# Will this change to a Trainium2 kernel pass its check?

The kernel runs 3 model parts in a row (ast, owsm, falcon3) on the 8 cores of one Trainium2 chip. It is written with Tile and Bass and kept as a source tree under src/, which a build step joins into one file. The check builds it, runs it in the instruction-level simulator with the race detector on, and compares the outputs with a reference. The source before the change passes.

## The change

~~~diff
--- a/src/ast/attend.py
+++ b/src/ast/attend.py
@@ -23,8 +23,7 @@
         done.append(s.dve.step(nc.vector.tensor_tensor(out, mixed, root, ALU.mult)))
         return done[-1]
     values = project.Values(s, l, relayed)
-    values.part(0)
-    Pipeline(s, tiles, lambda t: t % 2 == 1, part, finish).run({1: lambda: values.part(1), 2: lambda: values.part(2), 3: values.ready})
+    Pipeline(s, tiles, lambda t: t % 2 == 1, part, finish).run({0: lambda: values.part(0), 1: lambda: values.part(1), 2: lambda: values.part(2), 3: values.ready})
     arrived, free = s.exchange.scatter(f"scatter_a{l}", got(a), sent(a), "R p s b t -> s p b (R t)", [done[-1]])
     s.free.give("send", free)
     return arrived
--- a/src/ast/config.py
+++ b/src/ast/config.py
@@ -1,8 +1,8 @@
 LAYERS, D, KT, FF = 2, 768, 6, 3072
 Q, HALF = 320, 40
 Q_TILES = ((0, 107), (107, 107), (214, 106))
-LOADS = [("a0up5", "a1oB"), ("a1down3", "out1")]
-EXCHANGES = ["gather_a0a", "gather_a0b", "scatter_a0", "gather_a1a", "gather_a1b", "scatter_a1", "y0"]
+LOADS = [("a0down1", "a1up2"), ("a1down5", "out1")]
+EXCHANGES = ["scatter_a0", "gather_a1a", "gather_a1b", "scatter_a1", "y0"]
 TURN_BANKS, OUT_BANKS, BACK_BANKS, UP_BANKS, BIAS_BANK, WARM_BANK = (4, 5), (0, 1), (4, 5), (2, 3, 6, 7), 7, 6
 WARM_NORM, WARM_GATHER, WARM_SCATTER, WARM_FEED = 10, (5, 9), 6, 5
 
--- /dev/null
+++ b/src/ast/first.py
@@ -0,0 +1,116 @@
+import concourse.bass as bass
+from concourse import mybir
+from src.ast import project
+from src.ast.config import BIAS_BANK, D, HALF, KT, Q
+from src.common import norm, warm
+from src.common.arena import C, P
+from src.common.order import Loads
+ALU, ACT = mybir.AluOpType, mybir.ActivationFunctionType
+GROUPS = ((0, 1), (2, 3), (4,))
+CORES = ((0, 3), (3, 6), (6, 8))
+BANKS = ((1, 5), (6, 7), (6, 7))
+BLOCKS = ((192, 0, 0, 2), (320, 128, 4, 3))
+ROOT, SHIFT = 10, 15
+def load(s):
+    x, marks = s.ins["ast_x"][:, :].rearrange("(i p) f -> p i f", p=P), []
+    for lo, hi in ((0, 1), (1, 3), (3, 5)):
+        loads = Loads(s.tc, f"x{lo}")
+        loads.start(s.nc.sync.dma_start(out=s.a["xall"][:, lo:hi], in_=x[:, lo:hi]))
+        marks += [loads.all()] * (hi - lo)
+    return marks
+class First:
+    def __init__(self, s, landed):
+        self.s, self.nc, self.landed = s, s.nc, landed
+        self.root, self.centred, self.turned, self.ready = {}, {}, {}, {}
+        self.half = bass.ds((s.core(s.pe) % 2) * HALF, HALF)
+    def col(self, at, n=1):
+        return self.s.a["stats"][:, at:at + n]
+    def stats(self, i):
+        s, nc, v, act = self.s, self.nc, self.s.dve, self.s.act
+        v.wait(self.landed[i])
+        for h in range(2):
+            mark = v.step(nc.vector.bn_stats(s.a["small"][:, 12 * i + 6 * h:12 * i + 6 * h + 6], s.a["xall"][:, i, 384 * h:384 * h + 384]))
+        v.wait(mark)
+        act.wait(v.step(nc.vector.bn_aggr(self.col(2 * i, 2), s.a["small"][:, 12 * i:12 * i + 12])))
+        act.wait(act.step(nc.scalar.activation(self.col(ROOT + i), self.col(2 * i + 1), ACT.Ln, bias=self.col(norm.EPS))))
+        self.root[i] = act.step(nc.scalar.activation(self.col(ROOT + i), self.col(ROOT + i), ACT.Exp, scale=-0.5))
+    def centre(self, i):
+        s, nc, v, act, out, x = self.s, self.nc, self.s.dve, self.s.act, self.s.a["xhats"][:, i], self.s.a["xall"][:, i]
+        v.wait(self.root[i])
+        if i % 4 == 0:
+            self.centred[i] = v.step(nc.vector.tensor_scalar(out, x, self.col(2 * i), self.col(ROOT + i), ALU.subtract, ALU.mult))
+        else:
+            act.wait(v.step(nc.vector.tensor_scalar(self.col(SHIFT + i), self.col(2 * i), self.col(ROOT + i), -1.0, ALU.mult, ALU.mult)))
+            self.centred[i] = act.step(nc.scalar.activation(out, x, ACT.Identity, bias=self.col(SHIFT + i), scale=self.col(ROOT + i)))
+    def place(self, g, k):
+        n = 128 * len(GROUPS[g])
+        return BANKS[g][k // 3], self.s.a.bank_bf(BANKS[g][k // 3], 1024)[:, n * (k % 3):n * (k % 3) + n]
+    def turn(self, g, j):
+        s = self.s
+        s.pe.wait(self.centred[GROUPS[g][j]])
+        if j == 0:
+            s.free.take(s.pe, of=BANKS[g])
+        for k in range(KT):
+            mm = self.nc.tensor.transpose(self.place(g, k)[1][:, 128 * j:128 * j + 128], s.a["xhats"][:, GROUPS[g][j], 128 * k:128 * k + 128], s.a["ident"][:])
+        self.turned[g] = s.pe.step(mm)
+    def gains(self, g):
+        s, nc, t = self.s, self.nc, 128 * GROUPS[g][0]
+        for k in range(KT):
+            (b, ps), gain, bias = self.place(g, k), s.cols[0].col("a0g_a", k), s.cols[0].col("a0b_a", k)
+            line, out = (s.act, s.dve)[k // 3], s.a["hallk"][:, k, t:t + 128 * len(GROUPS[g])]
+            line.wait(self.turned[g], s.cols[0].ready)
+            if line is s.dve:
+                self.ready[g, k] = line.step(nc.vector.tensor_scalar(out, ps, gain, bias, ALU.mult, ALU.add))
+            else:
+                self.ready[g, k] = line.step(nc.scalar.activation(out, ps, ACT.Identity, bias=bias, scale=gain))
+            s.free.give(b, self.ready[g, k])
+    def keys_and_queries(self, g, tiles=range(KT), blocks=BLOCKS):
+        s, a, pe, w = self.s, self.s.a, self.s.pe, self.s.stream.get("a0qkv")
+        t, n, (c0, c1) = 128 * GROUPS[g][0], 128 * len(GROUPS[g]), CORES[g]
+        for k in tiles:
+            pe.wait(self.ready[g, k])
+            queries = a["hallk"][:, k, :].rearrange("p (c t) -> p c t", c=C)[:, c0:c1, self.half]
+            for klo, qlo, kb, qb in blocks:
+                if k == 0 and g != 1:
+                    s.free.take(pe, of=[kb + g // 2, *([] if g else [qb])])
+                out = a.bank(kb + t // 512, 512)[:, t % 512:t % 512 + n]
+                self.nc.tensor.matmul(out, w[:, k, klo:klo + 128], a["hallk"][:, k, t:t + n], start=k == 0 and g != 1, stop=k == KT - 1, skip_group_check=True)
+                mm = self.nc.tensor.matmul(a.bank(qb, Q)[:, HALF * c0:HALF * c1], w[:, k, qlo:qlo + 128], queries, start=k == 0 and g == 0, stop=k == KT - 1, skip_group_check=True)
+        return pe.step(mm)
+def run(s, landed, meanwhile):
+    f = First(s, landed)
+    s.pe.wait(landed[0])
+    warm.keep(s, 0, 6, s.a["xall"][:, 0])
+    for i in (0, 1):
+        f.stats(i)
+    s.cols[0].turn(s.ident, BIAS_BANK)
+    for i in (0, 1):
+        f.centre(i)
+        f.turn(0, i)
+    f.stats(2)
+    f.gains(0)
+    f.stats(3)
+    for i in (2, 3):
+        f.centre(i)
+    f.keys_and_queries(0)
+    for line in (s.dve, s.act):
+        line.wait(s.filled)
+    biases, row = project.biases(s, 0)
+    for j in (0, 1):
+        f.turn(1, j)
+    f.stats(4)
+    f.gains(1)
+    f.centre(4)
+    f.keys_and_queries(1, range(3))
+    f.turn(2, 0)
+    f.keys_and_queries(1, range(3, KT))
+    f.gains(2)
+    meanwhile()
+    marks = []
+    for block in range(2):
+        done = f.keys_and_queries(2, blocks=BLOCKS[block:block + 1])
+        kb = BLOCKS[block][2]
+        keys = s.a.psum[:, kb:kb + 2, :].rearrange("p b f -> p (b f)")[:, 0:640].rearrange("p (i c) -> p i c", i=1)
+        marks.append(project.evacuate(s, block, keys, (done, done), biases))
+    return marks, [row]
+
--- a/src/ast/layer.py
+++ b/src/ast/layer.py
@@ -1,12 +1,15 @@
-from src.ast import attend, feed, norm, output, project
+from src.ast import attend, feed, first, norm, output, project
 from src.ast.config import LOADS
 def run(s, l, x, halves, others, each):
-    got = norm.attention(s, l, x, halves)
-    others[0]()
-    folded, biases = project.prepare(s, l)
-    s.stream.allow(LOADS[l][0], s.pe.last())
-    ready = project.keys_and_queries(s, l, got, folded, biases)
-    arrived = attend.run(s, l, ready, project.relay(s, got))
+    if l == 0:
+        ready, relayed = first.run(s, halves, others[0])
+    else:
+        got = norm.attention(s, l, x, halves)
+        others[0]()
+        folded, biases = project.prepare(s, l)
+        s.stream.allow(LOADS[l][0], s.pe.last())
+        ready, relayed = project.keys_and_queries(s, l, got, folded, biases), project.relay(s, got)
+    arrived = attend.run(s, l, ready, relayed)
     s.stream.allow(LOADS[l][1], s.exchange.left(f"scatter_a{l}"))
     others[1]()
     out = output.run(s, l, arrived)
--- a/src/ast/project.py
+++ b/src/ast/project.py
@@ -7,12 +7,15 @@
 QA, QB, KA, KB = range(4)
 COLUMNS = {QA: ("q", 0), QB: ("q", 128), KA: ("k", 0), KB: ("k", 128)}
 PART = {"q": 0, "k": 192, "v": 384}
+def biases(s, l):
+    _, columns = fold.bias_columns(s, BIAS_BANK, 0, [(f"a{l}b_{n}", lo, [], []) for n, lo in COLUMNS.values()], [s.qrows.ready()])
+    return columns, fold.value_row(s, BIAS_BANK, f"a{l}b_v", 192, [], [])[1]
 def prepare(s, l):
     w = s.stream.get(f"a{l}qkv", s.pe, s.dve)
     norm_bias = [s.cols[0].col16(f"a{l}b_a", k) for k in range(KT)]
     columns = [(f"a{l}b_{n}", lo, [w[:, k, PART[n] + lo:PART[n] + lo + 128] for k in range(KT)], norm_bias) for n, lo in COLUMNS.values()]
     _, biases = fold.bias_columns(s, BIAS_BANK, 0, columns, [s.qrows.ready(), s.cols[0].ready])
-    used, row = fold.value_row(s, BIAS_BANK, f"a{l}b_v", [w[:, k, 384:576] for k in range(KT)], norm_bias)
+    used, row = fold.value_row(s, BIAS_BANK, f"a{l}b_v", 192, [w[:, k, 384:576] for k in range(KT)], norm_bias)
     s.pe.wait(row)
     return fold.gains(s, w, w, [s.cols[0].col(f"a{l}g_a", k) for k in range(KT)], [used]), biases
 def bias(s, c, rows=slice(0, 128)):
@@ -36,22 +39,21 @@
                 mm = nc.tensor.matmul(a.bank(b, Q), w[:, k, lo:lo + 128], rhs(k), start=k == 0, stop=k == KT - 1)
             if h:
                 done[b] = pe.step(mm)
-    marks = []
-    for block, c, kb, qb in ((0, KA, (0, 1), 2), (1, KB, (4, 5), 3)):
-        n = (128, 64)[block]
-        s.act.wait(done[kb[1]], biases)
-        out = a["kt"][0:n, block, :].rearrange("p (i c) -> p i c", i=2)
-        copied = s.act.step(nc.scalar.activation(out, a.bank(kb[0], Q, 2)[0:n], ACT.Identity, bias=bias(s, c, slice(0, n))))
-        for b in kb:
-            s.free.give(b, copied)
-        s.dve.wait(done[qb], biases)
-        for h in range(2 - block):
-            rows = slice(64 * h, 64 * h + 64)
-            out = a["qt"][rows, block, Q * h:Q * h + Q]
-            mark = s.dve.step(nc.vector.tensor_scalar(out, a.bank(qb, Q)[rows], bias(s, (QA, QB)[block], rows), 0.125, ALU.add, ALU.mult))
-        marks.append((copied, mark))
-        s.free.give(qb, mark)
-    return marks
+    return [evacuate(s, i, a.bank(4 * i, Q, 2), (done[4 * i + 1], done[2 + i]), biases) for i in range(2)]
+def evacuate(s, block, keys, done, biases):
+    nc, a, n, (kb, qb) = s.nc, s.a, (128, 64)[block], ((0, 2), (4, 3))[block]
+    s.act.wait(done[0], biases)
+    out = a["kt"][0:n, block, :].rearrange("p (i c) -> p i c", i=keys.shape[1])
+    copied = s.act.step(nc.scalar.activation(out, keys[0:n], ACT.Identity, bias=bias(s, (KA, KB)[block], slice(0, n))))
+    for b in (kb, kb + 1):
+        s.free.give(b, copied)
+    s.dve.wait(done[1], biases)
+    for h in range(2 - block):
+        rows = slice(64 * h, 64 * h + 64)
+        out = a["qt"][rows, block, Q * h:Q * h + Q]
+        mark = s.dve.step(nc.vector.tensor_scalar(out, a.bank(qb, Q)[rows], bias(s, (QA, QB)[block], rows), 0.125, ALU.add, ALU.mult))
+    s.free.give(qb, mark)
+    return copied, mark
 def relay(s, got):
     nc, a = s.nc, s.a
     for h in range(2):
@@ -59,14 +61,14 @@
         for i in range(2):
             src = a["hall"][:, 4 * i:4 * i + 4].rearrange("p c (k t) -> p k c t", k=KT)[:, 3 * h:3 * h + 3]
             mark = s.pool.step(nc.gpsimd.tensor_copy(a["hallk"][:, 3 * h:3 * h + 3].rearrange("p k (c t) -> p k c t", c=C)[:, :, 4 * i:4 * i + 4], src))
-    return mark
+    return [mark]
 class Values:
     def __init__(self, s, l, relayed):
         self.s, self.l, self.relayed, self.marks = s, l, relayed, []
     def part(self, i):
         s, nc, a, pe = self.s, self.s.nc, self.s.a, self.s.pe
         b, n, w = (6, 7, 6)[i], (2, 2, 1)[i], s.stream.get(f"a{self.l}qkv")
-        pe.wait(self.relayed)
+        pe.wait(*self.relayed)
         s.free.take(pe, of=[b])
         for j in range(n):
             t, out = 128 * (2 * i + j), a.bank(b, 384)[:, 192 * j:192 * j + 192]
--- a/src/common/arena.py
+++ b/src/common/arena.py
@@ -30,7 +30,7 @@
 OVER = [
     plan([("raw", [P, 2, P], F32)], FIXED["hidt"][0]), plan([("u32", [P, 1024], F32)], FIXED["hidt"][0]), plan([("biased", [P, 2, 640], F32)], FIXED["hidt"][0]),
     plan([("mixn", [P, 672], BF)], FIXED["send"][0]), plan([("toeplitz", [P, 2, 1152], BF)], OWSM["pair"][0]), plan([("hankel", [P, 2, 1152], BF)], OWSM["mtaps"][0] + 7680),
-    plan([("stage", [P, 3, P], BF)], OWSM["gated"][0]),
+    plan([("stage", [P, 3, P], BF)], OWSM["gated"][0]), plan([("xall", [P, 5, 768], BF)], OWSM["taps"][0]), plan([("xhats", [P, 5, 768], BF)], OWSM["mtaps"][0]),
     plan([("fall", [P, C, 8 * T], BF), ("fh", [P, 16, 96], BF), ("fsilu", [P, 2, 384], F32), ("fhid", [P, 8, 96], BF)], ATTEND["hallk"][0]),
     plan([("fpart", [P, 2048], BF), ("fgot", [P, C, 256], BF), ("fres", [P, 256], BF), ("ffin", [P, 256], BF), ("fout", [P, C, 256], BF)], OWSM["taps"][0]),
 ]
--- a/src/common/fold.py
+++ b/src/common/fold.py
@@ -6,7 +6,7 @@
     s.free.take(pe, of=[bank])
     ps = s.a.bank(bank, n)
     for i, (name, lo, tiles, norm_bias) in enumerate(columns):
-        nc.tensor.matmul(ps[:, i:i + 1], s.qrows.row(name, lo, 128), s.qrows.pick(name, 1), start=True, stop=False)
+        mm = nc.tensor.matmul(ps[:, i:i + 1], s.qrows.row(name, lo, 128), s.qrows.pick(name, 1), start=True, stop=not tiles)
         for k, w in enumerate(tiles):
             mm = nc.tensor.matmul(ps[:, i:i + 1], w, norm_bias[k], start=False, stop=k == len(tiles) - 1)
     used = pe.step(mm)
@@ -14,11 +14,11 @@
     done = s.dve.step(nc.vector.tensor_copy(s.a["biases"][:, at:at + n], ps))
     s.free.give(bank, done)
     return used, done
-def value_row(s, bank, name, tiles, norm_bias):
-    nc, pe, n = s.nc, s.pe, tiles[0].shape[-1]
+def value_row(s, bank, name, n, tiles, norm_bias):
+    nc, pe = s.nc, s.pe
     s.free.take(pe, of=[bank])
     ps = s.a.bank(bank, n)
-    nc.tensor.matmul(ps, s.qrows.pick(name, 128), s.qrows.row(name, 0, n), start=True, stop=False)
+    mm = nc.tensor.matmul(ps, s.qrows.pick(name, 128), s.qrows.row(name, 0, n), start=True, stop=not tiles)
     for k, w in enumerate(tiles):
         mm = nc.tensor.matmul(ps, norm_bias[k].broadcast_to([128, 128]), w, start=False, stop=k == len(tiles) - 1)
     used = pe.step(mm)
--- a/src/common/setup.py
+++ b/src/common/setup.py
@@ -1,5 +1,8 @@
+from src.ast import config as ast_config
+from src.ast import first
 from src.ast import plan as ast_plan
 from src.common import consts, norm
+import concourse.bass as bass
 from src.common.arena import T
 from src.common.order import Loads
 from src.common.vectors import Columns, Rows
@@ -7,26 +10,29 @@
 from src.owsm import plan as owsm_plan
 def begin(s):
     nc, a, ins = s.nc, s.a, s.ins
-    x = Loads(s.tc, "x")
-    x.start(nc.sync.dma_start(out=a["y_bf"][0:T, 0:768], in_=ins["ast_x"][:, :]))
-    s.stream.allow("a0qkv")
+    landed = first.load(s)
     s.table("natural_log_exp")
     for c, eps in ((norm.EPS, 1e-5), (norm.EPS6, 1e-6)):
         s.act.wait(s.dve.step(nc.vector.memset(a["stats"][:, c:c + 1], eps)))
     s.ident = consts.identity(s)
+    s.core(s.pe)
     s.pe.wait(s.ident)
     s.cols = [Columns(s, s.act, 0, ast_plan.columns(ins), ast_plan.BIAS16)]
     s.qrows = Rows(s, "qrows", s.sp, ast_plan.projection_rows(ins) + owsm_plan.projection_rows(ins), consts.fill(s, s.dve, "qrows"))
-    s.rows = Rows(s, "rows", s.sp, ast_plan.rows(ins) + owsm_plan.rows(ins), consts.fill(s, s.pool, "rows"))
-    return x.all()
+    s.stream.allow("a0qkv")
+    zeroed = consts.fill(s, s.pool, "rows")
+    s.filled = [consts.fill(s, s.pool, n) for n in ("qt", "kt", "send", "vrow")][-1]
+    s.rows = Rows(s, "rows", s.sp, ast_plan.rows(ins) + owsm_plan.rows(ins), zeroed)
+    s.stream.allow(ast_config.LOADS[0][0])
+    return landed
 def rest(s):
     nc, a, ins = s.nc, s.a, s.ins
-    s.act.step(nc.scalar.copy(a["x"][0:T, 0:768], a["y_bf"][0:T, 0:768]))
-    s.cols[0].turn(s.ident, 0)
-    s.dve.wait(*[consts.fill(s, s.pool, n) for n in ("qt", "kt", "send", "vrow")][-1:])
-    s.act.wait(s.pool.last())
+    x = Loads(s.tc, "own")
+    x.start(nc.sync.dma_start(out=a["y_bf"][0:T, 0:768], in_=ins["ast_x"][bass.ds(s.core(s.sp) * T, T), :]))
+    s.pool.wait(x.all())
+    s.own = s.pool.step(nc.gpsimd.tensor_copy(a["x"][0:T, 0:768], a["y_bf"][0:T, 0:768]))
+    s.free.give("y_bf", s.own)
     s.flip = consts.flip(s)
-    for line in (s.pe, s.pool, s.sp):
-        s.core(line)
-    s.cols += [Columns(s, s.act, 1, owsm_plan.columns(ins) + owsm_plan.taps(ins), owsm_plan.BIAS16, 16), Columns(s, s.act, 2, owsm_plan.merge_taps(ins) + falcon_plan.columns(ins))]
+    s.core(s.pool)
+    s.cols += [Columns(s, s.sp, 1, owsm_plan.columns(ins) + owsm_plan.taps(ins), owsm_plan.BIAS16, 16), Columns(s, s.sp, 2, owsm_plan.merge_taps(ins) + falcon_plan.columns(ins))]
 
--- a/src/common/warm.py
+++ b/src/common/warm.py
@@ -1,7 +1,8 @@
-def keep(s, bank, n):
+def keep(s, bank, n, rows=None):
     s.free.take(s.pe, of=[bank])
-    s.pe.wait(s.qrows.ready())
-    rows = s.a["qrows"]
+    if rows is None:
+        s.pe.wait(s.qrows.ready())
+        rows = s.a["qrows"]
     for _ in range(n):
         mm = s.nc.tensor.matmul(s.a.bank(bank, 512), rows[:, 0:128], rows[:, 0:512], start=True, stop=True)
     s.pe.step(mm)
--- a/src/main.py
+++ b/src/main.py
@@ -1,7 +1,7 @@
 from src import schedule
 ALL, QUAD = ("core_a", "core_b", "hbm"), ("core_a", "core_b")
 def input_shard_spec():
-    spec = {"ast_x": (ALL, None), "owsm_pos_bias": (ALL, None)}
+    spec = {"owsm_pos_bias": (ALL, None)}
     for n in "qkv":
         spec |= {f"ast_w_{n}": (None, None, QUAD), f"ast_b_{n}": (None, QUAD), f"owsm_w_{n}": (None, ALL), f"owsm_b_{n}": (ALL,)}
     return spec | {"falcon3_w_gate": (None, ALL), "falcon3_w_up": (None, ALL), "falcon3_w_down": (ALL, None)}
--- a/src/owsm/project.py
+++ b/src/owsm/project.py
@@ -8,7 +8,7 @@
     nc, v, w = s.nc, s.dve, s.stream.get("oqkv", s.pe, s.dve)
     norm_bias = [s.cols[1].col16("b_a", k) for k in range(KT)]
     _, biases = fold.bias_columns(s, BIAS_BANK, 0, [(f"b_{n}", 0, [w[:, i, k, :] for k in range(KT)], norm_bias) for i, n in enumerate("qk")], [])
-    used, row = fold.value_row(s, BIAS_BANK, "b_v", [w[:, V, k, :] for k in range(KT)], norm_bias)
+    used, row = fold.value_row(s, BIAS_BANK, "b_v", 128, [w[:, V, k, :] for k in range(KT)], norm_bias)
     s.pe.wait(row)
     by_tile = w[:].rearrange("p n k f -> p k n f")
     v.wait(fold.gains(s, by_tile, by_tile, [s.cols[1].col("g_a", k) for k in range(KT)], [used]))
--- a/src/schedule.py
+++ b/src/schedule.py
@@ -35,10 +35,10 @@
         s = self.s
         s.nc.sync.dma_start(out=out[:, :], in_=self.rows[:, :], max_dma_last_dim=512, cond=s.core(s.sp) == 0)
 def ast(s):
-    x, loaded = s.a["y_bf"], setup.begin(s)
-    halves = [(loaded, ast_norm.stats(s, x)(b, loaded)) for b in range(2)]
+    x, halves = s.a["x"], setup.begin(s)
     clean, made, hankel = [], [], []
     def columns():
+        s.dve.wait(s.own)
         for i, c in enumerate(s.cols[1:]):
             c.turn(s.ident, ast_config.TURN_BANKS[i])
         clean.append(edges.clear(s))
@@ -55,7 +55,6 @@
         others = [bias if l else first, nothing if l else columns, lambda: diagonals(l)]
         each = owsm_norm.stats(s) if l == ast_config.LAYERS - 1 else ast_norm.stats(s, s.a["x"])
         halves = ast_layer.run(s, l, x, halves, others, each)
-        x = s.a["x"]
     return halves, made[-1], clean[0]
 def run(tc, ins, outs):
     s = State(tc, ins, outs)
~~~

## Review

The change places xall at the offset of taps and xhats at the offset of mtaps, so the memory plan decides first. Which tiles lie at those offsets in src/common/arena.py, with what sizes, and which overlays share them?

~~~text
$ cat -n src/common/arena.py | sed -n '1,80p'
1	from concourse import mybir
2	BF, F32 = mybir.dt.bfloat16, mybir.dt.float32
3	BASE, END = 16512, 229344
4	P, T, C = 128, 80, 8
5	def size(shape, dtype):
6	    n = 1
7	    for d in shape[1:]:
8	        n *= d
9	    return -(-n * (2 if dtype == BF else 4) // 32) * 32
10	def plan(entries, at):
11	    out = {}
12	    for name, shape, dtype in entries:
13	        out[name] = (at, shape, dtype)
14	        at += size(shape, dtype)
15	    return out, at
16	FIXED, AT = plan([
17	    ("ident", [P, P], BF), ("flip", [P, P], BF), ("cols", [P, 384], F32), ("cols16", [P, 32], BF), ("rows", [P, 1024], BF), ("qrows", [P, 640], BF),
18	    ("stats", [P, 64], F32), ("small", [P, 64], F32), ("roots", [P, 16], BF), ("rootb", [P, 2, 320], BF), ("biases", [P, 16], F32), ("x", [P, 1024], F32), ("y_bf", [P, 1024], BF),
19	    ("xhat", [P, 1024], BF), ("xmine", [P, 8 * T], BF), ("hmine", [P, 8, T], BF), ("yt", [P, 8, T], BF), ("hall", [P, C, 6 * T], BF), ("send", [P, 672], BF),
20	    ("recv", [P, C * 84], BF), ("vrow", [P, 192], BF), ("hidt", [P, 24, T], BF), ("spare", [P, 640], BF),
21	], BASE)
22	ATTEND, ATTEND_END = plan([
23	    ("hallk", [P, 6, C * T], BF), ("qt", [P, 2, 640], BF), ("kt", [P, 2, 640], BF), ("v", [P, 5, 192], BF), ("prob", [P, 3, 640], BF), ("probt", [P, 2, 5, P], BF),
24	], AT)
25	OWSM, OWSM_END = plan([
26	    ("hloc", [P, 8, T], BF), ("aext", [P, 8, 82], BF), ("uext", [P, 8, 86], BF), ("edge", [P, 2, 40], BF), ("edges", [P, 10, 2, 40], BF),
27	    ("valid", [P, 96], BF), ("pick", [P, 2, 96], BF), ("gated", [P, 8, 82], BF), ("pair", [P, 16, 82], BF), ("merged", [P, 16, T], BF),
28	    ("taps", [P, 40, P], BF), ("mtaps", [P, 48, P], BF),
29	], ATTEND_END)
30	OVER = [
31	    plan([("raw", [P, 2, P], F32)], FIXED["hidt"][0]), plan([("u32", [P, 1024], F32)], FIXED["hidt"][0]), plan([("biased", [P, 2, 640], F32)], FIXED["hidt"][0]),
32	    plan([("mixn", [P, 672], BF)], FIXED["send"][0]), plan([("toeplitz", [P, 2, 1152], BF)], OWSM["pair"][0]), plan([("hankel", [P, 2, 1152], BF)], OWSM["mtaps"][0] + 7680),
33	    plan([("stage", [P, 3, P], BF)], OWSM["gated"][0]),
34	    plan([("fall", [P, C, 8 * T], BF), ("fh", [P, 16, 96], BF), ("fsilu", [P, 2, 384], F32), ("fhid", [P, 8, 96], BF)], ATTEND["hallk"][0]),
35	    plan([("fpart", [P, 2048], BF), ("fgot", [P, C, 256], BF), ("fres", [P, 256], BF), ("ffin", [P, 256], BF), ("fout", [P, C, 256], BF)], OWSM["taps"][0]),
36	]
37	RING = OWSM_END
38	PLAN = FIXED | ATTEND | OWSM
39	for over, _ in OVER:
40	    PLAN = PLAN | over
41	assert FIXED["hidt"][0] + size([P, 1280], F32) <= AT and OVER[-2][1] <= ATTEND_END and OVER[-1][1] <= OWSM_END
42	class Arena:
43	    def __init__(self, tc):
44	        self.nc = tc.nc
45	        self.slab = self.nc.alloc_sbuf_tensor("arena", [P, (END - self.nc.sbuf_base) // 2 - 64], BF)
46	        self.psum = self.nc.alloc_psum_tensor("banks", [P, 8, 512], F32)
47	        self.t = {name: self.nc.alloc_sbuf_tensor_at(name, shape, dtype, offset=at) for name, (at, shape, dtype) in PLAN.items()}
48	        self.touched = {}
49	    def __getitem__(self, name):
50	        return self.touch(self.t[name])
51	    def touch(self, tensor):
52	        return self.touched.setdefault(tensor.name, tensor)
53	    def bank(self, b, width, n=1):
54	        return self.psum[:, b:b + n, 0:width] if n > 1 else self.psum[:, b, 0:width]
55	    def bank_bf(self, b, width):
56	        return self.psum[:, b, 0:width // 2].bitcast(BF)
~~~

The plan answers: taps holds 40 x 128 x 2 = 10240 bytes, so xall with 5 x 768 x 2 = 7680 fits inside; xhats ends at mtaps + 7680, exactly where hankel begins. Writers of taps and mtaps in the schedule matter next. In which order does src/schedule.py start setup, the column turns and edges?

~~~text
$ cat -n src/schedule.py | sed -n '1,80p'
1	from src.ast import config as ast_config
2	from src.ast import layer as ast_layer
3	from src.ast import norm as ast_norm
4	from src.ast import plan as ast_plan
5	from src.common import setup
6	from src.common.arena import BF, T
7	from src.common.exchange import CORES, Exchange
8	from src.common.section import section
9	from src.common.state import State
10	from src.common.stream import Stream
11	from src.falcon3 import config as falcon_config
12	from src.falcon3 import down, hidden
13	from src.falcon3 import norm as falcon_norm
14	from src.falcon3 import plan as falcon_plan
15	from src.owsm import config as owsm_config
16	from src.owsm import edges
17	from src.owsm import layer as owsm_layer
18	from src.owsm import norm as owsm_norm
19	from src.owsm import plan as owsm_plan
20	from src.owsm import positions
21	from src.owsm import taps
22	class Result:
23	    def __init__(self, s, name, width):
24	        self.s, self.name, self.width = s, name, width
25	        self.rows, self.home = s.nc.dram_tensor(name, [640, width], BF, addr_space="Shared"), s.tc.alloc_semaphore(name + "_home")
26	    def send(self, after):
27	        self.got, gone = self.s.exchange.gather(self.name, self.rows[:, :], self.s.a["y_bf"][0:T, 0:self.width], "R t d -> S (R t) d", after)
28	        self.s.free.give("y_bf", gone)
29	    def arrive(self):
30	        self.s.pool.wait(self.got)
31	        self.s.nc.gpsimd.drain().then_inc(self.home, 1)
32	    def done(self):
33	        return self.home, 1, [self.rows[:, :]]
34	    def store(self, out):
35	        s = self.s
36	        s.nc.sync.dma_start(out=out[:, :], in_=self.rows[:, :], max_dma_last_dim=512, cond=s.core(s.sp) == 0)
37	def ast(s):
38	    x, loaded = s.a["y_bf"], setup.begin(s)
39	    halves = [(loaded, ast_norm.stats(s, x)(b, loaded)) for b in range(2)]
40	    clean, made, hankel = [], [], []
41	    def columns():
42	        for i, c in enumerate(s.cols[1:]):
43	            c.turn(s.ident, ast_config.TURN_BANKS[i])
44	        clean.append(edges.clear(s))
45	    def first():
46	        setup.rest(s)
47	        hankel.append(positions.load(s))
48	    def diagonals(l):
49	        made.append(taps.build(s, l, ast_config.LAYERS))
50	    def bias():
51	        s.toeplitz = positions.flip(s, hankel[0])
52	    def nothing():
53	        pass
54	    for l in range(ast_config.LAYERS):
55	        others = [bias if l else first, nothing if l else columns, lambda: diagonals(l)]
56	        each = owsm_norm.stats(s) if l == ast_config.LAYERS - 1 else ast_norm.stats(s, s.a["x"])
57	        halves = ast_layer.run(s, l, x, halves, others, each)
58	        x = s.a["x"]
59	    return halves, made[-1], clean[0]
60	def run(tc, ins, outs):
61	    s = State(tc, ins, outs)
62	    nc, a = s.nc, s.a
63	    y0, y1 = Result(s, "y0", 768), Result(s, "y1", 1024)
64	    names = ast_config.EXCHANGES + owsm_config.EXCHANGES + falcon_config.EXCHANGES
65	    shared = [a[n][:] for n in ("hall", "recv", "edges", "fall", "fgot", "fout")] + [y0.rows[:, :], y1.rows[:, :]]
66	    with nc.allow_low_precision("bf16 matmul operands"), tc.collective(replica_groups=CORES, shared_outs=shared, sems=2 * len(names)) as handle:
67	        s.exchange = Exchange(s, handle, names)
68	        pieces = ast_plan.pieces(ins) + owsm_plan.pieces(ins) + falcon_plan.pieces(ins)
69	        s.stream = Stream(tc, s.sp, s.pe, a.touch, pieces)
70	        with section(s, "layers", [y0.done()]):
71	            halves, made, clean = ast(s)
72	            mark = owsm_layer.branches(s, *owsm_layer.attention(s, halves, clean, y0), made)
73	            got = falcon_norm.send(s, mark)
74	        y0.store(outs[0])
75	        with section(s, "falcon", [y1.done()]):
76	            hid = hidden.run(s, falcon_norm.gain(s, got), lambda mark: y1.send([mark]))
77	            res = down.residual(s, y1.rows, y1.got)
78	            y1.arrive()
79	            got = down.run(s, hid)
80	        y1.store(outs[1])
~~~

It answers: at layer 0, others[0] runs setup.rest and positions.load and others[1] turns the columns and clears the edges; others[2] builds a share of the taps at each layer. Open hazards: Columns groups 1 and 2 now load on the SP queue and may share staging with group 0; banks 0 to 7 overlap; xall bytes against taps; y_bf and x; Rows fills. Where do Columns and Rows stage, and who waits for that memory?

~~~text
$ cat -n src/common/vectors.py | sed -n '1,80p'
1	from src.common.arena import P
2	from src.common.order import Loads
3	class Rows:
4	    def __init__(self, s, tile, line, table, zeroed):
5	        self.s, self.name, self.where, self.loads = s, tile, {}, Loads(s.tc, tile)
6	        line.wait(zeroed)
7	        for r, names, n, src, at in table:
8	            for i, name in enumerate(names):
9	                self.where[name] = (r + i * n, at)
10	            self.loads.start(line.eng.dma_start(out=self.tile()[r:r + n * len(names), at:at + src.shape[-1]], in_=src))
11	    def tile(self):
12	        return self.s.a[self.name]
13	    def ready(self):
14	        return self.loads.all()
15	    def row(self, name, lo, n):
16	        at = self.where[name][1] + lo % 1024
17	        assert at + n <= self.tile().shape[-1]
18	        return self.tile()[:, at:at + n]
19	    def pick(self, name, n, lo=0):
20	        r = self.where[name][0] + lo // 1024
21	        one = self.s.a["ident"][:, r:r + 1]
22	        return one if n == 1 else one.broadcast_to([P, n])
23	class Columns:
24	    def __init__(self, s, line, block, table, also16=(), at16=0):
25	        self.s, self.where, self.block, self.loads, self.at16 = s, {}, block, Loads(s.tc, f"cols{block}"), at16
26	        self.rows = 0
27	        for names, src in table:
28	            k = src.shape[0]
29	            for i, name in enumerate(names):
30	                self.where[name] = 128 * block + self.rows + i * (k // len(names))
31	            self.loads.start(line.eng.dma_start(out=s.a["stage"][self.rows:self.rows + k, block, :], in_=src))
32	            self.rows += k
33	        assert self.rows <= P
34	        self.first16, self.n16 = (self.where[also16[0]], also16[1]) if also16 else (0, 0)
35	    def turn(self, ident, bank):
36	        s, n = self.s, self.rows
37	        out = s.a.bank_bf(bank, P)[:, 0:n]
38	        s.pe.wait(ident, self.loads.all())
39	        s.free.take(s.pe, of=[bank])
40	        s.dve.wait(s.pe.step(s.nc.tensor.transpose(out, s.a["stage"][0:n, self.block, :], s.a["ident"][0:n, 0:n])))
41	        at = slice(128 * self.block, 128 * self.block + n)
42	        self.ready = s.dve.step(s.nc.vector.tensor_copy(s.a["cols"][:, at], out))
43	        if self.n16:
44	            lo = self.first16 - 128 * self.block
45	            self.ready = s.dve.step(s.nc.vector.tensor_copy(s.a["cols16"][:, self.at16:self.at16 + self.n16], out[:, lo:lo + self.n16]))
46	        s.free.give(bank, self.ready)
47	    def col(self, name, k):
48	        at = self.where[name] + k
49	        return self.s.a["cols"][:, at:at + 1]
50	    def col16(self, name, k):
51	        at = self.where[name] + k - self.first16 + self.at16
52	        return self.s.a["cols16"][:, at:at + 1]
~~~

It answers: each Columns object stages in its own block of stage and turn waits for its loads; banks are taken from s.free. SP now carries x, qrows, the stream, rows, own x and later columns in one order. What does src/common/stream.py make SP wait for when allow extends to a0down1, and who releases the ring bytes?

~~~text
$ cat -n src/common/stream.py | sed -n '1,80p'
1	from src.common import arena
2	from src.common.order import Loads
3	LANES, SHORT = 3, 2048
4	class Piece:
5	    def __init__(self, name, shape, parts, late=False):
6	        self.name, self.shape, self.parts, self.late = name, shape, parts, late
7	        self.bytes = arena.size(shape, arena.BF)
8	def by_rows(name, src):
9	    k = src.shape[0] // 128
10	    return Piece(name, [128, k, src.shape[1]], [((slice(None), j), src[128 * j:128 * j + 128, :]) for j in range(k)])
11	class Stream:
12	    def __init__(self, tc, sp, pe, touch, pieces):
13	        self.nc, self.sp, self.pe, self.touch, self.pieces = tc.nc, sp, pe, touch, pieces
14	        self.lanes = [Loads(tc, f"lane{i}") for i in range(LANES)]
15	        self.index = {p.name: i for i, p in enumerate(pieces)}
16	        self.next, self.limit, self.gates, self.marks, self.used, self.tile, self.landed = 0, 0, {}, {}, [], {}, {}
17	        at, live = arena.RING, []
18	        for i, p in enumerate(pieces):
19	            if at + p.bytes > arena.END:
20	                at = arena.RING
21	            p.at, at = at, at + p.bytes
22	            p.need = max((j + 1 for j, q in live if q.at < p.at + p.bytes and p.at < q.at + q.bytes), default=0)
23	            live = [(j, q) for j, q in live if j >= p.need] + [(i, p)]
24	    def allow(self, last, *marks):
25	        self.gates[self.limit] = marks
26	        self.limit = self.index[last] + 1
27	        self.run()
28	    def run(self):
29	        while self.next < self.limit and self.pieces[self.next].need <= len(self.used):
30	            p, lane = self.pieces[self.next], self.lanes[self.next % LANES]
31	            self.sp.wait(lane.all(), *self.gates.pop(self.next, ()), *self.used[p.need - 1:p.need] if p.need else ())
32	            t = self.tile[p.name] = self.touch(self.nc.alloc_sbuf_tensor_at("w_" + p.name, p.shape, arena.BF, offset=p.at))
33	            for where, src in p.parts:
34	                lane.start(self.nc.sync.dma_start(out=t[where], in_=src, max_dma_last_dim=SHORT))
35	            self.landed[p.name] = lane.all()
36	            self.next += 1
37	    def get(self, name, *lines):
38	        for line in lines or (self.pe,):
39	            line.wait(self.landed[name])
40	        return self.touch(self.tile[name])
41	    def done(self, name, mark):
42	        last = self.index[name]
43	        for i in range(len(self.used), last + 1):
44	            if i == last or not self.pieces[i].late:
45	                self.marks.setdefault(i, mark)
46	        while len(self.used) in self.marks:
47	            self.used.append(max([self.marks[len(self.used)], *self.used[-1:]], key=lambda m: m[1]))
48	        self.run()
~~~

It answers: run issues a piece when its need is met by used, so SP waits on its lane, the gate marks and freed slots. How does src/common/exchange.py number its semaphores, and what do scatter and gather wait for before writing into other cores?

~~~text
$ cat -n src/common/exchange.py | sed -n '1,80p'
1	from src.common.order import Arrival
2	CORES = [list(range(8))]
3	class Exchange:
4	    def __init__(self, s, handle, names):
5	        self.s, self.cc = s, handle
6	        self.got = {n: Arrival(handle.sems[2 * i]) for i, n in enumerate(names)}
7	        self.sent = {n: Arrival(handle.sems[2 * i + 1]) for i, n in enumerate(names)}
8	    def _send(self, name, out, in_, after, how):
9	        nc, got, sent = self.s.nc, self.got[name], self.sent[name]
10	        self.s.pool.wait(*after)
11	        inc = self.cc.remote_dma_broadcast_einops(out, in_, remote_sem=got.handle, local_sem=sent.handle, **how)
12	        return got.add(inc), sent.add(nc.gpsimd.remote_dma_broadcast_local_sem_inc)
13	    def gather(self, name, out, in_, pattern, after):
14	        return self._send(name, out, in_, after, {"repeat": pattern})
15	    def scatter(self, name, out, in_, pattern, after):
16	        return self._send(name, out, in_, after, {"rearrange": pattern})
17	    def left(self, name):
18	        return self.sent[name], self.sent[name].n
19	    def settle(self):
20	        self.s.pool.wait(*[(e, e.n) for e in (*self.sent.values(), *self.got.values()) if e.n])
~~~

It answers: each exchange has its own pair of semaphores by name, and _send makes Pool wait for the given marks. Next come the bytes: xall under taps, xhats under mtaps, y_bf, small and the hallk tile. Which lines of src touch these tiles, take or give y_bf, load tables, or define the core number?

~~~text
$ grep -rnE 'y_bf|"(m?taps|small|x|send|stats)"|(EPS6?|EPS, EPS6) =|def core|\.table\(|\.core\(|def (take|give)' src
src/schedule.py:27:        self.got, gone = self.s.exchange.gather(self.name, self.rows[:, :], self.s.a["y_bf"][0:T, 0:self.width], "R t d -> S (R t) d", after)
src/schedule.py:28:        self.s.free.give("y_bf", gone)
src/schedule.py:36:        s.nc.sync.dma_start(out=out[:, :], in_=self.rows[:, :], max_dma_last_dim=512, cond=s.core(s.sp) == 0)
src/schedule.py:38:    x, loaded = s.a["y_bf"], setup.begin(s)
src/schedule.py:56:        each = owsm_norm.stats(s) if l == ast_config.LAYERS - 1 else ast_norm.stats(s, s.a["x"])
src/schedule.py:58:        x = s.a["x"]
src/common/tokens.py:21:        out = a["y_bf"] if last else a["x"]
src/common/tokens.py:23:            s.free.take(s.dve, of=["y_bf"])
src/common/tokens.py:44:            added = s.dve.step(nc.vector.tensor_tensor(out[0:T, c], a["x"][0:T, c], ps, ALU.add))
src/common/norm.py:4:MEAN, VAR, ROOT, EPS, EPS6 = 60, 61, 62, 63, 59
src/common/norm.py:6:    return s.a["stats"][0:T, c:c + n]
src/common/arena.py:18:    ("stats", [P, 64], F32), ("small", [P, 64], F32), ("roots", [P, 16], BF), ("rootb", [P, 2, 320], BF), ("biases", [P, 16], F32), ("x", [P, 1024], F32), ("y_bf", [P, 1024], BF),
src/common/arena.py:19:    ("xhat", [P, 1024], BF), ("xmine", [P, 8 * T], BF), ("hmine", [P, 8, T], BF), ("yt", [P, 8, T], BF), ("hall", [P, C, 6 * T], BF), ("send", [P, 672], BF),
src/common/arena.py:28:    ("taps", [P, 40, P], BF), ("mtaps", [P, 48, P], BF),
src/common/arena.py:32:    plan([("mixn", [P, 672], BF)], FIXED["send"][0]), plan([("toeplitz", [P, 2, 1152], BF)], OWSM["pair"][0]), plan([("hankel", [P, 2, 1152], BF)], OWSM["mtaps"][0] + 7680),
src/common/arena.py:35:    plan([("fpart", [P, 2048], BF), ("fgot", [P, C, 256], BF), ("fres", [P, 256], BF), ("ffin", [P, 256], BF), ("fout", [P, C, 256], BF)], OWSM["taps"][0]),
src/common/order.py:32:    def take(self, *lines, of):
src/common/order.py:37:    def give(self, name, *marks):
src/common/setup.py:10:    x = Loads(s.tc, "x")
src/common/setup.py:11:    x.start(nc.sync.dma_start(out=a["y_bf"][0:T, 0:768], in_=ins["ast_x"][:, :]))
src/common/setup.py:13:    s.table("natural_log_exp")
src/common/setup.py:15:        s.act.wait(s.dve.step(nc.vector.memset(a["stats"][:, c:c + 1], eps)))
src/common/setup.py:24:    s.act.step(nc.scalar.copy(a["x"][0:T, 0:768], a["y_bf"][0:T, 0:768]))
src/common/setup.py:26:    s.dve.wait(*[consts.fill(s, s.pool, n) for n in ("qt", "kt", "send", "vrow")][-1:])
src/common/setup.py:30:        s.core(line)
src/common/state.py:12:    def core(self, line):
src/common/attention.py:14:        return self.s.a["small"][0:n, 3 * t + kind:3 * t + kind + 1]
src/owsm/norm.py:7:    y = s.a["y_bf"][0:T]
src/owsm/norm.py:17:    y = a["y_bf"][0:T]
src/owsm/norm.py:41:    s.table("gelu_apprx_tanh")
src/owsm/norm.py:48:    s.pool.step(nc.gpsimd.tensor_copy(a["x"][0:T, 0:768], a["y_bf"][0:T, 0:768]))
src/owsm/norm.py:49:    return s.pool.step(nc.gpsimd.tensor_copy(a["x"][0:T, 768:1024], a["y_bf"][0:T, 0:256]))
src/owsm/edges.py:24:        slot = a["edges"][:, bass.ds(s.core(g) + near, 1), side, :]
src/owsm/mlp.py:8:    nc, a, x = s.nc, s.a, s.a["x"][0:T]
src/owsm/mlp.py:24:    s.table("silu")
src/owsm/mlp.py:41:    s.table("natural_log_exp")
src/owsm/project.py:18:    s.free.take(g, of=["send"])
src/owsm/unit.py:28:    s.table("natural_log_exp")
src/owsm/merge.py:19:                    mm = nc.tensor.matmul(out, a["mtaps"][:, MERGE_TAPS * f + j, :], a["pair"][:, f, j:j + T], start=False, stop=j == MERGE_TAPS - 1)
src/owsm/merge.py:27:    return tail(s, "merge", a["merged"], copied, [8 * h + k for h in ORDER for k in range(8)], lambda b, mark: norm.stat(s, b, a["x"][0:T, 512 * b:512 * b + 512], mark))
(53 lines in all)
~~~

It answers in part: the output was cut at 40 of 53 lines, so the list is incomplete; stats columns 59 to 63 hold EPS6, MEAN, VAR, ROOT and EPS, clear of First's 0 to 19; the tile small is shared with common/attention.py. Which banks does the Pipeline take for scores, and which steps take banks 6 and 7?

~~~text
$ cat -n src/common/attention.py | sed -n '1,80p'
1	from concourse import mybir
2	ALU, ACT, AX = mybir.AluOpType, mybir.ActivationFunctionType, mybir.AxisListType
3	SCORES, TURN, MIX = ((0, 1), (2, 3)), (4, 5), (6, 7)
4	class Tile:
5	    def __init__(self, q, k, v, nq, group, mix, root, ready, bias=None):
6	        self.q, self.k, self.v, self.nq, self.group, self.mix, self.root, self.ready, self.bias = q, k, v, nq, group, mix, root, ready, bias
7	class Pipeline:
8	    def __init__(self, s, tiles, on_dve, part, finish):
9	        self.on_dve, self.open = on_dve, []
10	        self.s, self.nc, self.tiles, self.part, self.finish = s, s.nc, tiles, part, finish
11	        self.top, self.exp, self.root, self.turned, self.copied, self.mixed = ([None] * len(tiles) for _ in range(6))
12	    def small(self, t, kind):
13	        n = self.tiles[t].nq
14	        return self.s.a["small"][0:n, 3 * t + kind:3 * t + kind + 1]
15	    def prob(self, t):
16	        return self.s.a["prob"][0:self.tiles[t].nq, t % 3]
17	    def scores(self, t):
18	        s, nc, x = self.s, self.nc, self.tiles[t]
19	        s.pe.wait(*x.ready)
20	        s.free.take(s.pe, of=SCORES[t % 2])
21	        out = s.a.bank(SCORES[t % 2][0], 320, 2)[0:x.nq]
22	        for i in range(2):
23	            mm = nc.tensor.matmul(out[:, i, :], x.q, x.k[:, 320 * i:320 * i + 320], start=True, stop=True)
24	        s.dve.wait(s.pe.step(mm), *([self.exp[t - 2]] if x.bias is not None and t >= 2 else []))
25	        if x.bias is None:
26	            src, sign = out, 1.0
27	            self.top[t] = s.dve.step(nc.vector.tensor_reduce(self.small(t, 0), out, AX.XY, ALU.max, negate=True))
28	        else:
29	            src, sign = s.a["biased"][0:x.nq, t % 2, :].rearrange("q (i r) -> q i r", i=2), -1.0
30	            bias = x.bias.rearrange("q (i r) -> q i r", i=2)
31	            self.top[t] = s.dve.step(nc.vector.tensor_tensor_reduce(src, out, bias, -1.0, 3.0e38, ALU.add, ALU.min, self.small(t, 0)))
32	        self.src = src, sign
33	    def weigh(self, t):
34	        s, nc, x, (src, sign) = self.s, self.nc, self.tiles[t], self.src
35	        s.act.wait(self.top[t], *([self.turned[t - 3]] if t >= 3 else []))
36	        self.exp[t] = s.act.step(nc.scalar.activation(self.prob(t).rearrange("q (i r) -> q i r", i=2), src, ACT.Exp, bias=self.small(t, 0), scale=sign, accum_out=self.small(t, 1)))
37	        for b in SCORES[t % 2]:
38	            s.free.give(b, self.exp[t] if x.bias is None else self.top[t])
39	    def turn(self, t):
40	        s, nc, n, b = self.s, self.nc, self.tiles[t].nq, TURN[t % 2]
41	        s.pe.wait(self.exp[t])
42	        s.free.take(s.pe, of=[b])
43	        out = s.a.bank_bf(b, 640).rearrange("p (j q) -> p j q", j=5)[:, :, 0:n]
44	        for j in range(5):
45	            mm = nc.tensor.transpose(out[:, j, :], self.prob(t)[:, 128 * j:128 * j + 128], s.a["ident"][0:n, 0:n])
46	        self.turned[t] = s.pe.step(mm)
47	        line = s.dve if self.on_dve(t) else s.act
48	        line.wait(self.turned[t], *([self.mixed[t - 2]] if t >= 2 else []))
49	        copy = nc.scalar.copy if line is s.act else nc.vector.tensor_copy
50	        self.copied[t] = line.step(copy(s.a["probt"][:, t % 2, :, 0:n], out))
51	        s.free.give(b, self.copied[t])
52	        s.dve.wait(self.exp[t])
53	        self.root[t] = s.dve.step(nc.vector.reciprocal(s.a["roots"][0:n, t:t + 1], self.small(t, 1)))
54	    def mix(self, t):
55	        s, nc, x = self.s, self.nc, self.tiles[t]
56	        banks = sorted({x.mix[0], x.root[0]})
57	        if t == 0 or self.tiles[t - 1].group != x.group:
58	            s.free.take(s.pe, of=banks)
59	        s.pe.wait(self.root[t])
60	        b, at = x.root
61	        mm = nc.tensor.matmul(s.a.bank(b, 512)[:, at:at + x.nq], s.a["roots"][0:x.nq, t:t + 1].broadcast_to([x.nq, 128]), s.a["ident"][0:x.nq, 0:x.nq], start=True, stop=True)
62	        rooted = s.pe.step(mm)
63	        s.pe.wait(self.copied[t])
64	        b, at = x.mix
65	        for j in range(5):
66	            mm = nc.tensor.matmul(s.a.bank(b, 512)[:, at:at + x.nq], x.v(j), s.a["probt"][:, t % 2, j, 0:x.nq], start=j == 0, stop=j == 4)
67	        self.mixed[t] = s.pe.step(mm)
68	        if t + 1 == len(self.tiles) or self.tiles[t + 1].group != x.group:
69	            self.open.append((x, self.mixed[t], rooted if len(banks) == 2 else self.mixed[t], banks))
70	    def close(self, x, mixed, rooted, banks):
71	        s, g = self.s, x.group
72	        rows, n = self.part(g)
73	        b, at = x.root
74	        root = s.a["rootb"][rows, g % 2, 0:n]
75	        s.act.wait(rooted)
76	        s.free.take(s.act, of=[("rootb", g % 2)])
77	        s.dve.wait(s.act.step(self.nc.scalar.copy(root, s.a.bank(b, 512)[rows, at + x.nq - n:at + x.nq])), mixed)
78	        done = self.finish(g, s.a.bank(x.mix[0], n)[rows], root)
79	        for name in (("rootb", g % 2), *banks):
80	            s.free.give(name, done)
~~~

It answers: scores takes banks 0 to 3, turn 4 and 5, mix 6 and 7, through s.free; lines 81 on, where run orders callback 0, were not shown. The largest open hazard is First's start=False writes into columns never started themselves (group 1, and the queries of group 2). Which docs lines state what start clears in a PSUM bank?

~~~text
$ grep -rnE 'start=(True|False)|start_tensor|has_written|pending.?zero|zero.?region|skip_group_check|accumulat.*(flag|bit|bank|group)' docs
(library or docs, not printed)
~~~

It answers, in docs/trainium-docs/memories/02-psum.md lines 105 to 160: on TRN2 a start clears the written bits of its whole bank in the 32-partition quadrants it writes, and a later unstarted matmul overwrites a column whose bit is still clear. First's disjoint columns after one start per bank fit this. Does run in src/common/attention.py call callback 0, and before what?

~~~text
$ cat -n src/common/attention.py | sed -n '79,125p'
79	        for name in (("rootb", g % 2), *banks):
80	            s.free.give(name, done)
81	    def run(self, hooks):
82	        n = len(self.tiles)
83	        for t in range(n + 3):
84	            if t < n:
85	                self.scores(t)
86	            while self.open:
87	                self.close(*self.open.pop())
88	            if 0 <= t - 2 < n:
89	                self.turn(t - 2)
90	            if t < n:
91	                self.weigh(t)
92	            if t in hooks:
93	                hooks[t]()
94	            if 0 <= t - 3 < n:
95	                self.mix(t - 3)
96	        self.close(*self.open.pop())
~~~

It answers: hooks[0] runs after scores(0) and weigh(0) and before the first mix at t = 3, so part(0) is issued. Still open: whether the simulator accepts keys and queries reopened with start=False after a stop. What does lib/concourse do with skip_group_check and closed groups?

~~~text
$ grep -rnE 'skip_group_check|open group|closed group|group.{0,30}(is|not|still|never|already) (open|closed|started|stopped)|pending group' lib/concourse
(library or docs, not printed)
~~~

It shows kernels/einsum.py line 739 passing the flag and the stub naming it, but not the check itself, so that acceptance stays likely rather than proven. Next are the counts. In src/common/order.py, how do step, wait, Loads, take and give behave, for names never given and for waits on marks from several engines?

~~~text
$ cat -n src/common/order.py | sed -n '1,80p'
1	class Line:
2	    def __init__(self, tc, eng, name):
3	        self.eng, self.sem, self.n, self.seen = eng, tc.alloc_semaphore(name), 0, {}
4	    def step(self, inst):
5	        inst.then_inc(self.sem, 1)
6	        self.n += 1
7	        return self, self.n
8	    def last(self):
9	        return self, self.n
10	    def wait(self, *marks):
11	        for by, n in marks:
12	            if n > self.seen.get(by, 0):
13	                self.eng.wait_ge(by.sem, n)
14	                self.seen[by] = n
15	class Loads:
16	    def __init__(self, tc, name):
17	        self.sem, self.n = tc.alloc_semaphore(name), 0
18	    def start(self, dma):
19	        dma.then_inc(self.sem, 16)
20	        self.n += 16
21	    def all(self):
22	        return self, self.n
23	class Arrival:
24	    def __init__(self, handle):
25	        self.handle, self.sem, self.n = handle, handle.sem, 0
26	    def add(self, n):
27	        self.n += n
28	        return self, self.n
29	class Credits:
30	    def __init__(self):
31	        self.users = {}
32	    def take(self, *lines, of):
33	        for name in of:
34	            marks = self.users.pop(name, ())
35	            for line in lines:
36	                line.wait(*marks)
37	    def give(self, name, *marks):
38	        self.users[name] = [*self.users.get(name, ()), *marks]
~~~

It answers: a mark is a counter (an engine's Line, a Loads or an Arrival) with a count, a wait is issued only if newer than seen, give adds marks, and a name never given yields no wait. Still open: the dynamic half slice, and who writes taps and mtaps over xall and xhats, and hankel right behind xhats. Which lines under src show those writers and the slices?

~~~text
$ grep -rnE '"(taps|mtaps|hankel|hallk)"\]|bass\.ds|HALF\b|self\.core|partition_id|def (core|build|load|flip|clear)\b|hankel|affine_select' src
src/schedule.py:40:    clean, made, hankel = [], [], []
src/schedule.py:47:        hankel.append(positions.load(s))
src/schedule.py:51:        s.toeplitz = positions.flip(s, hankel[0])
src/common/arena.py:32:    plan([("mixn", [P, 672], BF)], FIXED["send"][0]), plan([("toeplitz", [P, 2, 1152], BF)], OWSM["pair"][0]), plan([("hankel", [P, 2, 1152], BF)], OWSM["mtaps"][0] + 7680),
src/common/arena.py:34:    plan([("fall", [P, C, 8 * T], BF), ("fh", [P, 16, 96], BF), ("fsilu", [P, 2, 384], F32), ("fhid", [P, 8, 96], BF)], ATTEND["hallk"][0]),
src/common/arena.py:35:    plan([("fpart", [P, 2048], BF), ("fgot", [P, C, 256], BF), ("fres", [P, 256], BF), ("ffin", [P, 256], BF), ("fout", [P, C, 256], BF)], OWSM["taps"][0]),
src/common/state.py:12:    def core(self, line):
src/common/state.py:14:            self.pid[line] = line.eng.partition_id()
src/common/consts.py:7:    v.wait(g.step(nc.gpsimd.affine_select(out=a["raw"][:, 1, :], in_=a["raw"][:, 0, :], pattern=pattern, compare_op=ALU.is_equal, fill=0.0, base=base, channel_multiplier=1)))
src/common/consts.py:11:def flip(s):
src/owsm/edges.py:7:def clear(s):
src/owsm/edges.py:24:        slot = a["edges"][:, bass.ds(s.core(g) + near, 1), side, :]
src/owsm/project.py:16:def clear(s):
src/owsm/project.py:56:            mark = s.pool.step(nc.gpsimd.tensor_copy(a["hallk"][:, 3 * h:3 * h + 3].rearrange("p k (c t) -> p k c t", c=C)[:, :, 4 * i:4 * i + 4], src))
src/owsm/project.py:70:                mm = nc.tensor.matmul(out, a["hallk"][:, k, t:t + 128], w[:, V, k, :], start=False, stop=k == XT - 1)
src/owsm/merge.py:19:                    mm = nc.tensor.matmul(out, a["mtaps"][:, MERGE_TAPS * f + j, :], a["pair"][:, f, j:j + T], start=False, stop=j == MERGE_TAPS - 1)
src/owsm/taps.py:5:def build(s, part, parts):
src/owsm/local.py:14:                mm = nc.tensor.matmul(a.bank(b, 4 * WIN)[:, WIN * k:WIN * k + WIN], a["taps"][:, TAPS * (4 * i + k) + j, :], a["uext"][:, 4 * i + k, j:j + WIN], start=j == 0, stop=j == TAPS - 1)
src/owsm/positions.py:6:def load(s):
src/owsm/positions.py:10:        loads.start(s.nc.sync.dma_start(out=s.a["hankel"][:, h, :], in_=bass.AP(tensor=src.tensor, offset=src.offset, ap=[[1, P], [1, WIDTH]])))
src/owsm/positions.py:12:def flip(s, loads):
src/owsm/positions.py:18:        s.dve.wait(s.pe.step(nc.tensor.matmul(a.bank(b, PART), a["flip"][:], a["hankel"][:, h, at:at + PART], start=True, stop=True)))
src/ast/config.py:2:Q, HALF = 320, 40
src/ast/project.py:3:from src.ast.config import BIAS_BANK, HALF, KT, Q, WARM_BANK, WARM_GATHER
src/ast/project.py:24:    half = bass.ds((s.core(pe) % 2) * HALF, HALF)
src/ast/project.py:61:            mark = s.pool.step(nc.gpsimd.tensor_copy(a["hallk"][:, 3 * h:3 * h + 3].rearrange("p k (c t) -> p k c t", c=C)[:, :, 4 * i:4 * i + 4], src))
src/ast/project.py:75:                mm = nc.tensor.matmul(out, a["hallk"][:, k, t:t + 128], w[:, k, 384:576], start=False, stop=k == KT - 1)
src/build.py:158:def load(name):
src/falcon3/down.py:28:    loads.start(s.nc.sync.dma_start(out=s.a["fres"][0:N], in_=y1[FIRST:FIRST + N, bass.ds((s.core(s.sp) % 4) * 256, 256)]))
~~~

It answers: src/ast/project.py line 24 already builds the same half slice, and positions.py line 10 writes hankel by SP, starting where xhats ends. Of taps.py it shows line 5, the head of build, but not the writes in its body. What result does the check give, with that writer and the simulator's group rule weighed as likely safe?

## Verdict

1. The change drops both layer-0 gathers; each core normalizes 640 rows through xall and xhats and fills hallk itself.
2. Bytes: xall needs 7680 of the 10240 in taps; xhats ends at mtaps + 7680, where hankel starts (arena.py 28, 32). The writers in taps.build were not read. They run after attend; gains(2) puts DVE and ACT behind turned[2], hence behind every centre, and scatter_a0 puts Pool behind DVE (exchange.py 10).
3. PSUM, the heaviest risk: group 1 and the queries of group 2 write with start=False; group 2's keys start their own bank. The first matmul in each bank clears its bits, columns are disjoint, no other start hits those banks in between, and 02-psum.md lines 105-160 make the first write overwrite. The simulator's use of skip_group_check was not seen: open, likely accepted.
4. Banks 1, 5, 6, 7 pass through give and take (order.py 32-38). hooks[0] precedes the first mix (attention.py 83-95).
5. x: formerly an ACT copy; now Pool copies it and DVE waits for s.own before tokens.py 44.
6. The zero fills: DVE and ACT wait for s.filled before vrow, kt and qt.
7. Queues: waits name earlier marks, and stream.py 29 issues only pieces whose need is met, so no cycle appears. Columns loads are awaited in vectors.py 38. Exchange semaphores are separate per name.
8. The half slice matches project.py 24. No hazard fires on the lines read.

Forecast: passes.

## The check

~~~text
tile_stack_ast_owsm_falcon3.py: 45 modules, 1627 lines
Relative error of output 0 in the simulator: 4.371e-03
Relative error of output 1 in the simulator: 5.430e-03
Relative error of output 2 in the simulator: 6.230e-03
1 passed
~~~

## What the pass rests on

The check passed: the simulator accepts the unstarted groups, which carry skip_group_check=True. A later start would hit just finished columns, so it likely matters less than the fill wait. What does fill in src/common/consts.py write, on which engine and after which wait?

~~~text
$ grep -rnE 'vrow|memset|def (fill|flip|identity|value_row|diagonal)|\.wait\(|tensor_copy|fill' src/common/consts.py
6:    g.wait(ones)
7:    v.wait(g.step(nc.gpsimd.affine_select(out=a["raw"][:, 1, :], in_=a["raw"][:, 0, :], pattern=pattern, compare_op=ALU.is_equal, fill=0.0, base=base, channel_multiplier=1)))
8:    return v.step(nc.vector.tensor_copy(a[out][:], a["raw"][:, 1, :]))
9:def identity(s):
10:    return _diagonal(s, "ident", [[-1, P]], 0, s.dve.step(s.nc.vector.memset(s.a["raw"][:, 0, :], 1.0)))
11:def flip(s):
13:def fill(s, line, name, value=0.0):
15:    return line.step(engine.memset(s.a[name][:], value))
~~~

The value row is the other side of the same hazard. Which engine writes the value row in src/common/fold.py, into which tile, and what does it wait for before writing?

~~~text
$ cat -n src/common/fold.py | sed -n '1,50p'
1	from concourse import mybir
2	ALU = mybir.AluOpType
3	def bias_columns(s, bank, at, columns, after):
4	    nc, pe, n = s.nc, s.pe, len(columns)
5	    pe.wait(*after)
6	    s.free.take(pe, of=[bank])
7	    ps = s.a.bank(bank, n)
8	    for i, (name, lo, tiles, norm_bias) in enumerate(columns):
9	        mm = nc.tensor.matmul(ps[:, i:i + 1], s.qrows.row(name, lo, 128), s.qrows.pick(name, 1), start=True, stop=not tiles)
10	        for k, w in enumerate(tiles):
11	            mm = nc.tensor.matmul(ps[:, i:i + 1], w, norm_bias[k], start=False, stop=k == len(tiles) - 1)
12	    used = pe.step(mm)
13	    s.dve.wait(used)
14	    done = s.dve.step(nc.vector.tensor_copy(s.a["biases"][:, at:at + n], ps))
15	    s.free.give(bank, done)
16	    return used, done
17	def value_row(s, bank, name, n, tiles, norm_bias):
18	    nc, pe = s.nc, s.pe
19	    s.free.take(pe, of=[bank])
20	    ps = s.a.bank(bank, n)
21	    mm = nc.tensor.matmul(ps, s.qrows.pick(name, 128), s.qrows.row(name, 0, n), start=True, stop=not tiles)
22	    for k, w in enumerate(tiles):
23	        mm = nc.tensor.matmul(ps, norm_bias[k].broadcast_to([128, 128]), w, start=False, stop=k == len(tiles) - 1)
24	    used = pe.step(mm)
25	    s.dve.wait(used)
26	    done = s.dve.step(nc.vector.tensor_copy(s.a["vrow"][0:1, 0:n], ps[0:1]))
27	    s.free.give(bank, done)
28	    return used, done
29	def gains(s, out, w, columns, after):
30	    v = s.dve
31	    v.wait(*after)
32	    for k, c in enumerate(columns):
33	        mark = v.step(s.nc.vector.tensor_scalar(out[:, k], w[:, k], c, None, ALU.mult))
34	    return mark
~~~

They answer: fill is a memset on the line it is given, here Pool for vrow and kt; value_row writes vrow[0:1] by DVE after waiting just for its PE mark (fold.py 25 and 26). Consts.flip's Pool mark comes later, in meanwhile. Does the kernel fail without the s.filled wait, and on which tile?

The wait for s.filled in First's run puts DVE and ACT behind Pool's memsets of qt, kt, send and vrow. Before the change setup.rest made DVE and ACT wait for these fills; the change removes those waits there. Without the wait, DVE writes vrow[0:1] after waiting in value_row just for the PE mark, and ACT writes kt after waiting in evacuate for a PE mark and the biases mark; no read line ties either to the Pool fills. DVE's qt write is later than the flip, whose wait on Pool (consts.py 7) likely covers it. The kernel should fail as a data race between a Pool memset and one of these writes.

~~~diff
--- a/src/ast/first.py
+++ b/src/ast/first.py
@@ -93,8 +93,6 @@
     for i in (2, 3):
         f.centre(i)
     f.keys_and_queries(0)
-    for line in (s.dve, s.act):
-        line.wait(s.filled)
     biases, row = project.biases(s, 0)
     for j in (0, 1):
         f.turn(1, j)
~~~

Data race: the race detector should stop the simulated run with RaceCondition between Pool's memset of vrow and DVE's value_row copy (fold.py 26), or, if not seen there, between Pool's memset of kt and ACT's write in evacuate.

~~~text
tile_stack_ast_owsm_falcon3.py: 45 modules, 1625 lines
E   concourse.bass_interp.WorkerRaceCondition: Worker process crashed during simulation: 1 (exit code 1), 2 (exit code 1), 3 (exit code 1), 4 (exit code 1), 5 (exit code 1), 6 (exit code 1), 7 (exit code 1), 8 (exit code 1)
E   Worker 1 raised bass_rust.RaceCondition: Single-core race (core 0)
E   WRITE(timed_kernel/vrow_114) without proper synchronization with prior op WRITE(timed_kernel/vrow_114) which is Pool instruction #11, but this WRITE is only synchronized with Pool instructions through #6.
E   Prior Instruction I-194 :  PL Memset out=[dt.bfloat16@timed_kernel/vrow_114_set:[[192, 128], [1, 192]]] mode=Const constant=0  update:S[pool]++1 layer=timed_kernel
E   Current Instruction I-369 : DVE TensorCopy wait:S[pe]>=7 out=[dt.bfloat16@timed_kernel/vrow_114_set:[[192, 1], [1, 192]]] in=[dt.float32@banks_set+3584:[[4096, 1], [1, 192]]]  update:S[dve]++1 layer=timed_kernel
E   Prior WRITE AP: PhysicalAccessPattern(ap=[[192, 128], [1, 192]], offset=0, dtype=dt.bfloat16, dynamic_ap_info=None, memref='timed_kernel/vrow_114', memsetref='timed_kernel/vrow_114_set', shape_register=None, bass_ap=None)
E   Current WRITE AP: PhysicalAccessPattern(ap=[[192, 1], [1, 192]], offset=0, dtype=dt.bfloat16, dynamic_ap_info=None, memref='timed_kernel/vrow_114', memsetref='timed_kernel/vrow_114_set', shape_register=None, bass_ap=None)
E   Shadow view of prior WRITE:50
E   Shadow view of current WRITE:192
E   Prior Instruction Traceback:
E     File "test_sim_stack_ast_owsm_falcon3.py", line 1161, in test_tile_stack_ast_owsm_falcon3
E       _rtest()
E     File "test_sim_stack_ast_owsm_falcon3.py", line 867, in test_tile_stack_ast_owsm_falcon3
E       _ret = tile_stack_ast_owsm_falcon3_kernel(tc, ins, outs)
E     File "src/main.py:9, in tile_stack_ast_owsm_falcon3_kernel
E       schedule__run(tc, ins, outs)
E     File "src/schedule.py:70, in schedule__run
E       halves, made, clean = schedule__ast(s)
E     File "src/schedule.py:38, in schedule__ast
E       x, halves = s.a["x"], common_setup__begin(s)
E     File "src/common/setup.py:24, in common_setup__begin
E       s.filled = [common_consts__fill(s, s.pool, n) for n in ("qt", "kt", "send", "vrow")][-1]
E     File "src/common/consts.py:15, in common_consts__fill
E       return line.step(engine.memset(s.a[name][:], value))
E   Current Instruction Traceback:
E     File "test_sim_stack_ast_owsm_falcon3.py", line 1161, in test_tile_stack_ast_owsm_falcon3
E       _rtest()
E     File "test_sim_stack_ast_owsm_falcon3.py", line 867, in test_tile_stack_ast_owsm_falcon3
E       _ret = tile_stack_ast_owsm_falcon3_kernel(tc, ins, outs)
E     File "src/main.py:9, in tile_stack_ast_owsm_falcon3_kernel
E       schedule__run(tc, ins, outs)
E     File "src/schedule.py:70, in schedule__run
E       halves, made, clean = schedule__ast(s)
E     File "src/schedule.py:57, in schedule__ast
E       halves = ast_layer__run(s, l, x, halves, others, each)
E     File "src/ast/layer.py:5, in ast_layer__run
E       ready, relayed = ast_first__run(s, halves, others[0])
E     File "src/ast/first.py:96, in ast_first__run
E       biases, row = ast_project__biases(s, 0)
E     File "src/ast/project.py:12, in ast_project__biases
...
E     File "src/common/fold.py:26, in common_fold__value_row
E       done = s.dve.step(nc.vector.tensor_copy(s.a["vrow"][0:1, 0:n], ps[0:1]))
E   caused by RuntimeError: in instruction I-369: OpDebugInfo(OpDebugInfoData { op_name: None, tensorizer_id: None, filename: Some("tile_stack_ast_owsm_falcon3.py"), lineno: Some(331), bass_funcname: Some("common_fold__value_row"), kernel_name: Some("test_tile_stack_ast_owsm_falcon3:timed_kernel"), 
E   (The other workers' errors are in this exception's `raised`, and on stderr.)
1 failed
~~~

## Why

In src/common/setup.py, Pool zeroes qt, kt, send and vrow, and the mark of the last fill is kept as s.filled. In src/ast/first.py, DVE and ACT wait for that mark before project.biases, which calls value_row, where DVE copies into vrow[0:1] (src/common/fold.py line 26). The changed kernel passed. With both waits deleted and nothing else altered, worker 1 raised RaceCondition: the vrow memset was Pool instruction #11, while DVE's copy was synchronized with Pool only through #6. The runs do not isolate ACT's wait, kt, the PSUM starts or the placement of xall and xhats.

Carry away: in these runs the DVE write of vrow held when DVE had waited for Pool's memset of it, and failed when DVE was synchronized only with earlier Pool instructions.

Read before the verdict: src/common/arena.py:1-80, src/schedule.py:1-80, src/common/vectors.py:1-80, src/common/stream.py:1-80, src/common/exchange.py:1-80, src/common/attention.py:1-80, src/common/attention.py:79-125, src/common/order.py:1-80.
